# Will this change to a Trainium2 kernel pass its check?

The kernel runs 3 model parts in a row (persimmon, moonl, qwen317) on the 8 cores of one Trainium2 chip. It is written with Tile and Bass and kept as a source tree under src/, which a build step joins into one file. The check builds it, runs it in the instruction-level simulator with the race detector on, and compares the outputs with a reference. The source before the change passes.

## The change

~~~diff
--- a/src/common/attend.py
+++ b/src/common/attend.py
@@ -53,10 +53,10 @@
             yield self.output(self.late_banks)
     def scores(self, u):
         job, pe = self.job, self.job.pe
-        u.banks = self.score_banks.next()
-        u.pair = u.banks[0].pair
+        banks = self.score_banks.next()
+        u.pair, u.banks = banks[0].pair, banks if u.keys > 512 else banks[:1]
         job.touch(u.pair, job.mem.table16, *self.view.operands[0])
-        hold(pe, u.banks[0].free, u.banks[1].free, *self.view.score_marks(u.tile))
+        hold(pe, *(b.free for b in u.banks), *self.view.score_marks(u.tile))
         for start in range(0, u.keys, 512):
             stop = min(start + 512, u.keys)
             terms = self.view.score_terms(u.head, u.tile, slice(start, stop))
@@ -74,7 +74,8 @@
         maxed = job.V.tick(job.dve.tensor_reduce(top, s, AX.X, Op.max, negate=True))
         hold(job.act, maxed, u.probs.free)
         u.exped = job.A.tick(job.act.activation(u.p, s, Act.Exp, bias=top, accum_out=u.total))
-        u.banks[0].free = u.banks[1].free = u.exped
+        for bank in u.banks:
+            bank.free = u.exped
     def flip(self, u):
         job, dve, pe = self.job, self.job.dve, self.job.pe
         hold(dve, u.exped)
--- a/src/persimmon/norm_in.py
+++ b/src/persimmon/norm_in.py
@@ -22,7 +22,7 @@
     return job.V.tick(dve.tensor_scalar(out[:], x[:], mean, scale, Op.subtract, Op.mult))
 def flip_half(job, half, normed, banks):
     m = job.mem
-    src, out = getattr(m, f"normed{half}"), getattr(m, f"flipped{half}")
+    src, out = getattr(m, f"normed{half}"), getattr(m, f"firstT{half}")
     job.touch(src, m.norm_cols)
     hold(job.dve, job.norm_cols_ready)
     hold(job.act, job.norm_cols_ready)
--- a/src/persimmon/opening.py
+++ b/src/persimmon/opening.py
@@ -38,31 +38,34 @@
         marks = norm_in.arrange(self.job, half)
         if half:
             plan.load_weights(self.job, marks[-2:])
-            plan.load_bias_rows(self.job)
         self.flipped.update(dict.fromkeys(range(3 * half, 3 * half + 3), marks))
     def banks(self, t):
-        return (self.mem.banks[7], self.mem.banks[6]) if t == 5 else (self.mem.banks[t % 3], self.mem.banks[3 + t % 3])
+        return (self.mem.banks[t], self.mem.banks[3 + t]) if t < 3 else (self.mem.banks[1], self.mem.banks[3])
     def all(self, t):
         self.full[t] = project(self.job, t, self.flipped[t], *self.banks(t))
+    def quarter(self, t, i):
+        self.full[t] = project(self.job, t, self.flipped[t], *self.banks(t), range(4 * i, 4 * i + 4))
     def begin(self, t):
         self.sets[t] = self.rotation.begin(t, self.full[t], *self.banks(t))
     def finish(self, t):
         self.rotation.finish(self.sets[t])
     def flip(self, t, bank):
         self.rotation.flip(t, self.sets[t], self.mem.banks[bank])
-    def projections(self, tiles, vectors):
-        for t in tiles:
-            self.all(t)
-            if t == 0:
-                self.spread(vectors)
-            if t == 1:
-                self.arrange(1)
-            self.begin(t)
-            if t:
-                self.finish(t - 1)
-            if t > 1:
-                self.flip(t - 2, 6 + t % 2)
-    def close(self, bank):
-        tables.columns(self.job, self.mem.banks[bank])
-        self.job.result([self.mem.hT], [self.sets[5].flipped])
+    def projections(self, vectors):
+        self.arrange(0)
+        self.all(0)
+        self.spread(vectors)
+        self.begin(0)
+        self.all(1)
+        self.arrange(1)
+        self.begin(1)
+        self.finish(0)
+        self.all(2)
+        self.begin(2)
+        self.finish(1)
+        self.flip(0, 7)
+        tables.columns(self.job, self.mem.banks[6])
+    def close(self):
+        plan.load_bias_rows(self.job)
+        self.job.result([self.mem.hT], [self.full[5]])
 
--- a/src/persimmon/plan.py
+++ b/src/persimmon/plan.py
@@ -30,15 +30,15 @@
         put(f"squares{i}", (128, 8, 64), F32, 164864 + 2048 * i, (0, 0))
         put(f"crossed{i}", (128, 8, 32), F32, 168960 + 1024 * i, (0, 0))
         put(f"qkr{i}", (128, 512), BF16, 171008 + 1024 * i, (0, 0))
-        put(f"qk_sums{i}", (128, 16), F32, 192256 + 64 * i, (0, 0))
-    put("turn_a", (128, 6, 2, 64), F32, 186112, (0, 0))
-    put("turn_b", (128, 6, 2, 32), F32, 189184, (0, 0))
+        put(f"qk_sums{i}", (128, 16), F32, 180288 + 64 * i, (0, 1))
+    put("turn_a", (128, 6, 2, 64), F32, 206432, (0.5, 0.5))
+    put("turn_b", (128, 6, 2, 32), F32, 193536, (0.5, 0.5))
     put("angles", (128, 2, 6, 16), BF16, 177792, (0, 0))
     put("head_gain", (128, 2, 64), F32, 183744, (0, 0))
     put("small_rows", (1, 896), BF16, 184256, (0, 0))
     put("norm_cols16", (128, 2, 16), BF16, 179968, (0, 0))
     put("norm_cols", (128, 2, 16), F32, 180032, (0, 0))
-    put("qkv_bias", (128, 768), BF16, 190720, (0, 0))
+    put("qkv_bias", (128, 768), BF16, 195072, (0.5, 0.5))
     put("normed0", (48, 2048), BF16, 147456, (0, 0))
     put("normed1", (48, 2048), BF16, 173056, (0, 0))
     put("table32", (128, 560), F32, 181248, (0, 0))
@@ -50,15 +50,17 @@
     attend.place(mem, "p_", 173056, (1, 2))
     for i in range(3):
         put(f"send{i}", (128, 2048), BF16, 181248 + 4096 * i, (1, 10))
-    put("flipped0", (128, 16, 48), BF16, 193536, (0, 4))
-    put("flipped1", (128, 16, 48), BF16, 195072, (0, 4))
+    put("firstT0", (128, 16, 48), BF16, 193536, (0, 0))
+    put("firstT1", (128, 16, 48), BF16, 195072, (0, 0))
+    put("flipped0", (128, 16, 48), BF16, 193536, (1, 4))
+    put("flipped1", (128, 16, 48), BF16, 195072, (1, 4))
     put("rows0", (48, 2048), BF16, 196608, (0, 11))
     put("rows1", (48, 2048), BF16, 200704, (0, 11))
     for t, at in enumerate((39936, 45056, 124160, 173056, 98304, 102400)):
         put(f"page{t}", (128, 2048), BF16, at, (9, 9))
     put("table16", (128, 560), BF16, 204800, (0, 11))
     put("vec_cols", (128, 128), F32, 205920, (0, 11))
-    put("bias_rows", (33, 2048), BF16, 206432, (0, 7))
+    put("bias_rows", (33, 2048), BF16, 206432, (1, 7))
     put("ones", (33, 128), BF16, 211776, (0, 7))
     put("room", (128, 32), F32, 210528, (0, 11))
     put("room2", (128, 32), F32, 210656, (0, 11))
--- a/src/persimmon/program.py
+++ b/src/persimmon/program.py
@@ -2,38 +2,49 @@
 from src.persimmon import attention, middle, mlp
 from src.persimmon.opening import Opening
 def opening(job, vectors, projected):
-    m, x = job.mem, job.exchange
+    m, x, waiting = job.mem, job.exchange, []
+    def step():
+        done = next(steps)
+        if done:
+            job.result([done[1]], done[2])
+            waiting.append(done[:2])
     with x.block([m.first0[:], m.first1[:]], sends=2):
         with job.section():
             first = Opening(job)
             first.norm(0)
-        x.gather(m.first0[:], m.flipped0[:])
+        x.gather(m.first0[:], m.firstT0[:])
         with job.section():
             first.norm(1)
-        x.gather(m.first1[:], m.flipped1[:])
+        x.gather(m.first1[:], m.firstT1[:])
     with job.section():
-        first.arrange(0)
-        first.projections(range(5), vectors)
+        first.projections(vectors)
         steps = attention.begin(job).tiles(range(6), job.send_rows)
         advance(steps, 2)
-        first.all(5)
+        for t in (3, 4, 5):
+            for i in range(4):
+                first.quarter(t, i)
+                step()
+                if i == 0:
+                    first.flip(t - 2, 7)
+                if i == 1:
+                    first.finish(t - 1)
+            first.begin(t)
         projected(first.full[5])
-        first.begin(5)
-        advance(steps, 1)
-        first.finish(4)
-        first.flip(3, 7)
-        advance(steps, 2)
+        step()
         first.flip(4, 7)
-        advance(steps, 1)
+        step()
         first.finish(5)
-        advance(steps, 2)
+        step()
+        step()
         first.flip(5, 7)
-        first.close(7)
-    return first.own, steps
-def attention_and_up(job, own, steps, raised):
+        first.close()
+    return first.own, steps, waiting
+def attention_and_up(job, own, steps, waiting, raised):
     m, x = job.mem, job.exchange
     received = m.numbered("recv", range(6))
-    for t in range(6):
+    for t, rows in waiting:
+        x.scatter(received[t][:], rows[:])
+    for t in range(len(waiting), 6):
         if t == 4:
             with job.section():
                 advance(steps, 1)
--- a/src/persimmon/qkv.py
+++ b/src/persimmon/qkv.py
@@ -1,10 +1,11 @@
 from src.common.order import hold
 from src.persimmon.config import BLOCKS, COLS
-def project(job, t, flipped, qk_bank, v_bank):
+def project(job, t, flipped, qk_bank, v_bank, blocks=range(BLOCKS)):
     m, pe = job.mem, job.pe
     job.touch(m.hT, m.wqkv, qk_bank.pair, v_bank.pair)
-    hold(pe, qk_bank.free, v_bank.free)
-    for k in range(BLOCKS):
+    if blocks.start == 0:
+        hold(pe, qk_bank.free, v_bank.free)
+    for k in blocks:
         hold(pe, flipped[k])
         if k % 8 == 0:
             hold(pe, *job.wqkv_marks[k // 8])
--- a/src/schedule.py
+++ b/src/schedule.py
@@ -17,9 +17,9 @@
         moonl_plan.load_gate_up(job, [mark])
         moonl_plan.load_attention(job, [mark])
     with job.tc.manual_schedule():
-        own, steps = persimmon_program.opening(job, VECTORS, lambda mark: moonl_plan.load_projections(job, [mark]))
+        opened = persimmon_program.opening(job, VECTORS, lambda mark: moonl_plan.load_projections(job, [mark]))
         with job.exchange.block([t[:] for t in buffers], sends=35):
-            persimmon_program.attention_and_up(job, own, steps, raised)
+            persimmon_program.attention_and_up(job, *opened, raised)
             units, steps, projected = handover.down_and_entry(job, TILES)
             moonl_program.attention_and_middle(job, TILES, steps, ending.cover(job))
             ending.run(job, projected, units.read)
~~~

## Review

Nothing has been printed beyond the diff, which moves tiles in src/persimmon/plan.py and splits projections into quarters. This call is to find out which tiles lie where in src/persimmon/plan.py, with what phases, before the change.

~~~text
$ cat -n src/persimmon/plan.py | sed -n '1,80p'
1	import concourse.bass as bass
2	from src.common import attend
3	from src.common.arena import BF16, F32
4	EIGHT = ("core_a", "core_b", "hbm")
5	SHARDS = {
6	    **{f"persimmon_w_{n}": (None, EIGHT) for n in ("q", "k", "v", "up")},
7	    **{f"persimmon_b_{n}": (EIGHT,) for n in ("q", "k", "v", "up")},
8	    **{f"persimmon_w_{n}": (EIGHT, None) for n in ("o", "down")},
9	}
10	VECTORS = [f"persimmon_{n}" for n in ("g_m", "b_m", "b_up")]
11	def place(mem):
12	    put = mem.place
13	    put("first0", (128, 8, 16, 48), BF16, 0, (0, 0))
14	    put("first1", (128, 8, 16, 48), BF16, 12288, (0, 0))
15	    put("gathered0", (128, 8, 16, 48), BF16, 24576, (1, 4))
16	    put("gathered1", (128, 8, 16, 48), BF16, 36864, (1, 4))
17	    put("hT", (128, 16, 768), BF16, 24576, (0, 0))
18	    for i in range(6):
19	        put(f"recv{i}", (128, 2048), BF16, 4096 * i, (1, 11))
20	    put("wqkv", (128, 3, 16, 256), BF16, 49152, (0, 0))
21	    put("wup", (128, 16, 1024), BF16, 73728, (0, 4))
22	    put("wdn", (128, 8, 2048), BF16, 106496, (0, 6))
23	    put("wo", (128, 2, 2048), BF16, 139264, (0, 2))
24	    put("qkT", (128, 4, 768), BF16, 147456, (1, 2))
25	    put("v", (128, 6, 256), BF16, 153600, (0, 2))
26	    put("hidT", (128, 8, 6, 128), BF16, 139264, (3, 6))
27	    for i in range(2):
28	        put(f"qk{i}", (128, 8, 64), F32, 156672 + 2048 * i, (0, 0))
29	        put(f"turned{i}", (128, 8, 64), F32, 160768 + 2048 * i, (0, 0))
30	        put(f"squares{i}", (128, 8, 64), F32, 164864 + 2048 * i, (0, 0))
31	        put(f"crossed{i}", (128, 8, 32), F32, 168960 + 1024 * i, (0, 0))
32	        put(f"qkr{i}", (128, 512), BF16, 171008 + 1024 * i, (0, 0))
33	        put(f"qk_sums{i}", (128, 16), F32, 192256 + 64 * i, (0, 0))
34	    put("turn_a", (128, 6, 2, 64), F32, 186112, (0, 0))
35	    put("turn_b", (128, 6, 2, 32), F32, 189184, (0, 0))
36	    put("angles", (128, 2, 6, 16), BF16, 177792, (0, 0))
37	    put("head_gain", (128, 2, 64), F32, 183744, (0, 0))
38	    put("small_rows", (1, 896), BF16, 184256, (0, 0))
39	    put("norm_cols16", (128, 2, 16), BF16, 179968, (0, 0))
40	    put("norm_cols", (128, 2, 16), F32, 180032, (0, 0))
41	    put("qkv_bias", (128, 768), BF16, 190720, (0, 0))
42	    put("normed0", (48, 2048), BF16, 147456, (0, 0))
43	    put("normed1", (48, 2048), BF16, 173056, (0, 0))
44	    put("table32", (128, 560), F32, 181248, (0, 0))
45	    put("vec_rows", (128, 128), BF16, 183488, (0, 0))
46	    put("res0", (48, 2048), F32, 156672, (1, 5))
47	    put("res1", (48, 2048), F32, 164864, (1, 7))
48	    for i in range(2):
49	        put(f"relu{i}", (128, 384), F32, 151552 + 1536 * i, (3, 4))
50	    attend.place(mem, "p_", 173056, (1, 2))
51	    for i in range(3):
52	        put(f"send{i}", (128, 2048), BF16, 181248 + 4096 * i, (1, 10))
53	    put("flipped0", (128, 16, 48), BF16, 193536, (0, 4))
54	    put("flipped1", (128, 16, 48), BF16, 195072, (0, 4))
55	    put("rows0", (48, 2048), BF16, 196608, (0, 11))
56	    put("rows1", (48, 2048), BF16, 200704, (0, 11))
57	    for t, at in enumerate((39936, 45056, 124160, 173056, 98304, 102400)):
58	        put(f"page{t}", (128, 2048), BF16, at, (9, 9))
59	    put("table16", (128, 560), BF16, 204800, (0, 11))
60	    put("vec_cols", (128, 128), F32, 205920, (0, 11))
61	    put("bias_rows", (33, 2048), BF16, 206432, (0, 7))
62	    put("ones", (33, 128), BF16, 211776, (0, 7))
63	    put("room", (128, 32), F32, 210528, (0, 11))
64	    put("room2", (128, 32), F32, 210656, (0, 11))
65	    put("eps", (128, 2), F32, 210784, (0, 11))
66	def load_inputs(job):
67	    m, ins, load = job.mem, job.ins, job.stream.load
68	    job.touch(m.wqkv, m.norm_cols16)
69	    cols = ((j, ins[f"persimmon_{n}"].rearrange("(p k) -> p k", k=16)) for j, n in enumerate(("g_a", "b_a")))
70	    job.norm_cols_marks = [load(m.norm_cols16[:, j, :], src) for j, src in cols]
71	    job.wqkv_marks = [[], []]
72	    for part in range(2):
73	        for j, n in enumerate("qkv"):
74	            w = ins[f"persimmon_w_{n}"].rearrange("(p k) c -> p k c", k=16)
75	            ks = slice(8 * part, 8 * part + 8)
76	            job.wqkv_marks[part].append(load(m.wqkv[:, j, ks, :], w[:, ks, :]))
77	def load_rows(job, batch, angles):
78	    m, ins, at = job.mem, job.ins, 0
79	    job.touch(m.small_rows, m.angles)
80	    for n in ("b_q", "b_k", "b_v", "g_qn", "g_kn"):
~~~

The placement lines give offsets and phase pairs such as (0, 0), so sharing depends on how the pairs are read. This call is to find out what is in src/common and src/persimmon and where the place method lies.

~~~text
$ grep -rnE 'def (place|touch|result|section|block|gather|scatter|arrange|tiles|output|hold|tick|advance|flip|begin|next|numbered)\(' src
src/qwen317/plan.py:10:def place(mem):
src/qwen317/enter.py:29:def flip(job, normed, bank):
src/moonl/project.py:75:    def arrange(self, half):
src/moonl/plan.py:15:def place(mem):
src/moonl/enter.py:17:def flip(job, half, normed, ready, gain, banks):
src/moonl/attention.py:35:def begin(job, marks):
src/common/arena.py:19:    def place(self, name, shape, dtype, at, phases):
src/common/arena.py:32:    def numbered(self, name, numbers):
src/common/order.py:8:    def tick(self, inst):
src/common/order.py:12:def hold(engine, *marks):
src/common/order.py:19:    def next(self):
src/common/exchange.py:10:    def block(self, buffers, sends):
src/common/exchange.py:19:    def scatter(self, dst, src):
src/common/exchange.py:21:    def gather(self, dst, src):
src/common/job.py:19:    def section(self):
src/common/job.py:29:    def touch(self, *tensors):
src/common/job.py:34:    def result(self, tensors, marks):
src/common/attend.py:7:def place(mem, prefix, at, phases):
src/common/attend.py:13:def advance(steps, n):
src/common/attend.py:35:    def tiles(self, tiles, send):
src/common/attend.py:78:    def flip(self, u):
src/common/attend.py:111:    def output(self, banks):
src/persimmon/norm_in.py:33:def arrange(job, half):
src/persimmon/opening.py:37:    def arrange(self, half):
src/persimmon/opening.py:47:    def begin(self, t):
src/persimmon/opening.py:51:    def flip(self, t, bank):
src/persimmon/plan.py:11:def place(mem):
src/persimmon/attention.py:25:def begin(job):
src/persimmon/rotate.py:49:    def begin(self, t, full, qk_bank, v_bank):
src/persimmon/rotate.py:83:    def flip(self, t, s, bank):
src/build.py:181:    def place(name):
~~~

The grep puts place and numbered in src/common/arena.py at lines 19 and 32. This call is to find out how phase pairs such as (0.5, 0.5) decide when a place may be reused.

~~~text
$ cat -n src/common/arena.py | sed -n '1,75p'
1	from concourse import mybir
2	from src.common.order import Ring
3	F32, BF16 = mybir.dt.float32, mybir.dt.bfloat16
4	SIZE = {F32: 4, BF16: 2}
5	BASE = 16512
6	BYTES = 212736
7	class Bank:
8	    def __init__(self, pair, half):
9	        self.pair = pair
10	        self.f32 = pair[:, 512 * half : 512 * half + 512]
11	        self.b16 = self.f32.bitcast(BF16)
12	        self.free = None
13	class Arena:
14	    def __init__(self, nc):
15	        self.nc, self.placed, self.mem = nc, [], {}
16	        self.slab = nc.alloc_sbuf_tensor("slab", [128, BYTES], mybir.dt.uint8)
17	        self.pairs = [nc.alloc_psum_tensor(f"pair{i}", [128, 1024], F32) for i in range(4)]
18	        self.banks = [Bank(self.pairs[i // 2], i % 2) for i in range(8)]
19	    def place(self, name, shape, dtype, at, phases):
20	        size = SIZE[dtype]
21	        for n in shape[1:]:
22	            size *= n
23	        assert at % 32 == 0 and at + size <= BYTES, (name, at, size)
24	        for other, lo, hi, first, last in self.placed:
25	            apart = at >= hi or lo >= at + size or phases[0] > last or first > phases[1]
26	            assert apart, f"{name} at {at}+{size} meets {other} at {lo}..{hi}"
27	        self.placed.append((name, at, at + size, *phases))
28	        self.mem[name] = self.nc.alloc_sbuf_tensor_at(name, list(shape), dtype, offset=BASE + at)
29	        return self.mem[name]
30	    def __getattr__(self, name):
31	        return self.__dict__["mem"][name]
32	    def numbered(self, name, numbers):
33	        return [self.mem[f"{name}{i}"] for i in numbers]
34	    def ring(self, *numbers):
35	        return Ring(self.banks[i] for i in numbers)
~~~

The grep also puts touch, result and section in src/common/job.py. This call is to find out how a section orders tile releases and what a touch or a result waits for.

~~~text
$ cat -n src/common/job.py | sed -n '1,75p'
1	from contextlib import contextmanager
2	from src.common.arena import Arena
3	from src.common.exchange import Exchange
4	from src.common.order import Clock, hold
5	from src.common.stream import Stream
6	class Job:
7	    def __init__(self, tc, ins, outs):
8	        self.tc, self.nc, self.ins, self.outs = tc, tc.nc, ins, outs
9	        nc = tc.nc
10	        self.pe, self.dve, self.act, self.pool, self.sp = nc.tensor, nc.vector, nc.scalar, nc.gpsimd, nc.sync
11	        self.P, self.V, self.A, self.G = (Clock(tc, f"{n}_count") for n in ("pe", "dve", "act", "pool"))
12	        self.mem = Arena(nc)
13	        self.early, self.late = tc.alloc_semaphore("section_open"), tc.alloc_semaphore("section_result")
14	        self.stream = Stream(self, depth=12)
15	        self.exchange = Exchange(self)
16	        self.rank, self.rank_on_act = self.sp.partition_id(), self.act.partition_id()
17	        self.done, self.results = None, []
18	    @contextmanager
19	    def section(self):
20	        self.done, self.results = {(self.early, 1): [], (self.late, 1): []}, []
21	        with self.tc.tile_critical(done=self.done):
22	            self.pe.nop().then_inc(self.early, 1)
23	            yield
24	            hold(self.pool, *self.results)
25	            self.pool.nop().then_inc(self.late, 1)
26	        self.done = None
27	    def send_rows(self, tile):
28	        return getattr(self.mem, f"send{tile % 3}")
29	    def touch(self, *tensors):
30	        listed = self.done[self.early, 1]
31	        for t in tensors:
32	            if all(t.name != x.name for x in listed):
33	                listed.append(t[:])
34	    def result(self, tensors, marks):
35	        self.done[self.late, 1] += [t[:] for t in tensors]
36	        self.results += marks
~~~

The grep puts advance, tiles, flip and output in src/common/attend.py. This call is to find out what each step of the tiles generator issues, and which banks it holds, before the change.

~~~text
$ cat -n src/common/attend.py | sed -n '1,80p'
1	from concourse import mybir
2	from src.common.arena import BF16, F32
3	from src.common.order import Ring, Slot, hold
4	from src.common.warm import keep
5	Op, Act = mybir.AluOpType, mybir.ActivationFunctionType
6	AX = mybir.AxisListType
7	def place(mem, prefix, at, phases):
8	    for i in range(2):
9	        mem.place(f"{prefix}probs{i}", (128, 768), BF16, at + 1536 * i, phases)
10	        mem.place(f"{prefix}probsT{i}", (128, 768), BF16, at + 3072 + 1536 * i, phases)
11	        mem.place(f"{prefix}mixT{i}", (128, 256), BF16, at + 6144 + 512 * i, phases)
12	    mem.place(f"{prefix}soft_room", (128, 8), F32, at + 7168, phases)
13	def advance(steps, n):
14	    for _ in range(n):
15	        assert next(steps) is None
16	def finish(steps):
17	    while (done := next(steps)) is None:
18	        pass
19	    return done
20	class Unit:
21	    def __init__(self, tile, head):
22	        self.tile, self.head, self.keys = tile, head, 128 * (tile + 1)
23	class Attention:
24	    def __init__(self, job, view):
25	        m = job.mem
26	        self.job, self.view = job, view
27	        self.score_banks = Ring([m.banks[0:2], m.banks[2:4]])
28	        self.flip_banks, self.mix_bank = m.ring(4, 5), m.banks[6]
29	        self.out_banks, self.late_banks = m.ring(7), m.ring(7, 0, 1, 2, 3)
30	        pair = lambda name: Ring([Slot(getattr(m, f"{view.prefix}{name}{i}")) for i in range(2)])
31	        self.probs, self.flips, self.mixes = pair("probs"), pair("probsT"), pair("mixT")
32	        self.room = getattr(m, f"{view.prefix}soft_room")
33	        self.rooms = Ring([self.room[:, 2 * i : 2 * i + 2] for i in range(4)])
34	        self.chunks, self.copies = [], []
35	    def tiles(self, tiles, send):
36	        units = [Unit(t, h) for t in tiles for h in range(self.view.heads)]
37	        n = len(units)
38	        for i in range(-2, n + 1):
39	            keep(self.job, self.out_banks.items[0], self.view.fillers.get(i, 0))
40	            if i + 2 < n:
41	                self.scores(units[i + 2])
42	            if 0 <= i + 1 < n:
43	                self.soften(units[i + 1])
44	            if 0 <= i < n:
45	                self.flip(units[i])
46	            if i >= 1:
47	                self.mix(units[i - 1])
48	            done = [self.output(self.out_banks) for _ in range(min(self.view.chunks_a_step, len(self.chunks)))]
49	            if i >= 1 and units[i - 1].head == self.view.heads - 1:
50	                self.collect(units[i - 1], send(units[i - 1].tile))
51	            yield done[-1] if done else None
52	        while self.chunks:
53	            yield self.output(self.late_banks)
54	    def scores(self, u):
55	        job, pe = self.job, self.job.pe
56	        u.banks = self.score_banks.next()
57	        u.pair = u.banks[0].pair
58	        job.touch(u.pair, job.mem.table16, *self.view.operands[0])
59	        hold(pe, u.banks[0].free, u.banks[1].free, *self.view.score_marks(u.tile))
60	        for start in range(0, u.keys, 512):
61	            stop = min(start + 512, u.keys)
62	            terms = self.view.score_terms(u.head, u.tile, slice(start, stop))
63	            for j, (q, k) in enumerate(terms):
64	                ends = stop < u.keys and j == len(terms) - 1
65	                pe.matmul(u.pair[:, start:stop], q, k, start=j == 0, stop=ends)
66	        u.scored = job.P.tick(pe.matmul(u.pair[:, u.keys - 128 : u.keys], job.ident, job.causal, start=False, stop=True))
67	    def soften(self, u):
68	        job = self.job
69	        u.probs, room = self.probs.next(), self.rooms.next()
70	        top, u.total = room[:, 0:1], room[:, 1:2]
71	        job.touch(u.pair, self.room, u.probs.t)
72	        u.p, s = u.probs.t[:, : u.keys], u.pair[:, : u.keys]
73	        hold(job.dve, u.scored)
74	        maxed = job.V.tick(job.dve.tensor_reduce(top, s, AX.X, Op.max, negate=True))
75	        hold(job.act, maxed, u.probs.free)
76	        u.exped = job.A.tick(job.act.activation(u.p, s, Act.Exp, bias=top, accum_out=u.total))
77	        u.banks[0].free = u.banks[1].free = u.exped
78	    def flip(self, u):
79	        job, dve, pe = self.job, self.job.dve, self.job.pe
80	        hold(dve, u.exped)
~~~

The grep puts begin and flip of the rotation in src/persimmon/rotate.py, which the quarter loop now interleaves with attention steps. This call is to find out what begin, finish and flip of the rotation wait for, and which tiles and banks they touch.

~~~text
$ cat -n src/persimmon/rotate.py | sed -n '1,80p'
1	from concourse import mybir
2	from src.common.norms import inverse_root
3	from src.common.order import Ring, hold
4	from src.persimmon.config import EPS, HEAD, SCALE, TILES, TURN
5	Op, Act = mybir.AluOpType, mybir.ActivationFunctionType
6	AX = mybir.AxisListType
7	PARTS = ((slice(0, TURN), slice(TURN, 2 * TURN), -1.0), (slice(TURN, 2 * TURN), slice(0, TURN), 1.0))
8	def spread_rows(job, landed, angles_landed, banks):
9	    m, pe = job.mem, job.pe
10	    job.touch(m.ones, m.small_rows, m.qkv_bias, m.head_gain, *(b.pair for b in banks))
11	    job.ones_ready = job.V.tick(job.dve.memset(m.ones[:], 1.0))
12	    hold(pe, job.ones_ready, landed)
13	    pe.matmul(banks[0].f32, m.ones[:1, :], m.small_rows[:, :512], start=True, stop=True)
14	    full = job.P.tick(pe.matmul(banks[1].f32[:, :384], m.ones[:1, :], m.small_rows[:, 512:], start=True, stop=True))
15	    hold(job.dve, full)
16	    banks[0].free = job.V.tick(job.dve.tensor_copy(m.qkv_bias[:, :512], banks[0].f32))
17	    hold(job.act, full)
18	    job.act.activation(m.qkv_bias[:, 512:], banks[1].f32[:, :256], Act.Copy)
19	    gains = m.head_gain[:].rearrange("p j e -> p (j e)")
20	    banks[1].free = job.A.tick(job.act.activation(gains, banks[1].f32[:, 256:384], Act.Copy))
21	    job.spread_marks = [banks[0].free, banks[1].free]
22	    job.angles_landed = angles_landed
23	def tables(job):
24	    m, pool, G = job.mem, job.pool, job.G
25	    job.touch(m.turn_a, m.turn_b, m.angles, m.head_gain)
26	    hold(pool, *job.spread_marks, job.angles_landed)
27	    cos, sin = m.angles[:, 0], m.angles[:, 1]
28	    for j, scale in ((0, SCALE), (1, 1.0)):
29	        every = lambda cut: m.head_gain[:, j, cut].unsqueeze(1).broadcast_to([128, TILES, cut.stop - cut.start])
30	        rest = slice(2 * TURN, HEAD)
31	        for to, other, sign in PARTS:
32	            pool.tensor_tensor(m.turn_a[:, :, j, to], cos, every(to), Op.mult)
33	            last = G.tick(pool.tensor_tensor(m.turn_b[:, :, j, to], sin, every(other), Op.mult))
34	            hold(pool, last)
35	            last = G.tick(pool.tensor_scalar(m.turn_b[:, :, j, to], m.turn_b[:, :, j, to], sign * scale, None, Op.mult))
36	        last = G.tick(pool.tensor_copy(m.turn_a[:, :, j, rest], every(rest)))
37	        if scale != 1.0:
38	            hold(pool, last)
39	            last = G.tick(pool.tensor_scalar(m.turn_a[:, :, j, :], m.turn_a[:, :, j, :], scale, None, Op.mult))
40	    job.turn_ready = last
41	class Scratch:
42	    def __init__(self, m, i):
43	        self.qk, self.turned, self.squares = (getattr(m, f"{n}{i}") for n in ("qk", "turned", "squares"))
44	        self.crossed, self.qkr, self.sums = (getattr(m, f"{n}{i}") for n in ("crossed", "qkr", "qk_sums"))
45	        self.squared = self.reduced = self.summed = self.flipped = self.ready = None
46	class Rotation:
47	    def __init__(self, job):
48	        self.job, self.sets = job, Ring([Scratch(job.mem, i) for i in range(2)])
49	    def begin(self, t, full, qk_bank, v_bank):
50	        job, m, s = self.job, self.job.mem, self.sets.next()
51	        dve, act, pool = job.dve, job.act, job.pool
52	        job.touch(m.qkv_bias, m.v, m.turn_a, m.turn_b, qk_bank.pair, v_bank.pair)
53	        job.touch(s.qk, s.turned, s.squares, s.crossed)
54	        hold(dve, full, s.squared, s.summed, *job.spread_marks)
55	        flat = s.qk[:].rearrange("p h e -> p (h e)")
56	        qk = qk_bank.free = job.V.tick(dve.tensor_tensor(flat, qk_bank.f32, m.qkv_bias[:, :512], Op.add))
57	        hold(act, qk, s.reduced)
58	        s.squared = job.A.tick(act.activation(s.squares[:], s.qk[:], Act.Square))
59	        v_bank.free = job.V.tick(dve.tensor_tensor(m.v[:, t, :], v_bank.f32[:, :256], m.qkv_bias[:, 512:], Op.add))
60	        job.v_marks[t] = v_bank.free
61	        four = lambda ap: ap.rearrange("p (j h) e -> p j h e", j=2)
62	        spread = lambda ap: ap.unsqueeze(2).broadcast_to([128, 2, 4, ap.shape[-1]])
63	        hold(pool, qk, job.turn_ready, s.ready)
64	        turned = job.G.tick(pool.tensor_tensor(four(s.turned[:]), four(s.qk[:]), spread(m.turn_a[:, t]), Op.mult))
65	        for to, other, _ in PARTS:
66	            crossed = four(s.crossed[:, :, to])
67	            last = job.G.tick(pool.tensor_tensor(crossed, four(s.qk[:, :, other]), spread(m.turn_b[:, t, :, to]), Op.mult))
68	        hold(pool, turned, last)
69	        both = s.turned[:, :, : 2 * TURN]
70	        s.summed = job.G.tick(pool.tensor_tensor(both, both, s.crossed[:], Op.add))
71	        return s
72	    def finish(self, s):
73	        job, dve = self.job, self.job.dve
74	        sums, scale = s.sums[:, :8], s.sums[:, 8:]
75	        job.touch(s.sums, s.qkr, s.squares, s.turned)
76	        hold(dve, s.squared)
77	        s.reduced = job.V.tick(dve.tensor_reduce(sums, s.squares[:], AX.X, Op.add))
78	        ready = inverse_root(job, scale, sums, 1.0 / HEAD, EPS, s.reduced)
79	        hold(dve, ready, s.summed, s.flipped)
80	        out = s.qkr[:].rearrange("p (h e) -> p h e", h=8)
~~~

The diff changes project to accept a block range and to skip bank holds after the first quarter. This call is to find out how the rest of src/persimmon/qkv.py starts, stops and ticks the accumulation.

~~~text
$ cat -n src/persimmon/qkv.py | sed -n '1,50p'
1	from src.common.order import hold
2	from src.persimmon.config import BLOCKS, COLS
3	def project(job, t, flipped, qk_bank, v_bank):
4	    m, pe = job.mem, job.pe
5	    job.touch(m.hT, m.wqkv, qk_bank.pair, v_bank.pair)
6	    hold(pe, qk_bank.free, v_bank.free)
7	    for k in range(BLOCKS):
8	        hold(pe, flipped[k])
9	        if k % 8 == 0:
10	            hold(pe, *job.wqkv_marks[k // 8])
11	        rows, first, last = m.hT[:, k, 128 * t : 128 * t + 128], k == 0, k == BLOCKS - 1
12	        pe.matmul(qk_bank.f32, rows, m.wqkv[:, 0:2, k, :], start=first, stop=last)
13	        end = pe.matmul(v_bank.f32[:, :COLS], rows, m.wqkv[:, 2, k, :], start=first, stop=last)
14	    return job.P.tick(end)
~~~

The tail of the plan file holds load_weights and load_bias_rows; the diff moves the call of the latter from arrange to close. This call is to find out what those loads wait for and which tiles they write.

~~~text
$ cat -n src/persimmon/plan.py | sed -n '66,140p'
66	def load_inputs(job):
67	    m, ins, load = job.mem, job.ins, job.stream.load
68	    job.touch(m.wqkv, m.norm_cols16)
69	    cols = ((j, ins[f"persimmon_{n}"].rearrange("(p k) -> p k", k=16)) for j, n in enumerate(("g_a", "b_a")))
70	    job.norm_cols_marks = [load(m.norm_cols16[:, j, :], src) for j, src in cols]
71	    job.wqkv_marks = [[], []]
72	    for part in range(2):
73	        for j, n in enumerate("qkv"):
74	            w = ins[f"persimmon_w_{n}"].rearrange("(p k) c -> p k c", k=16)
75	            ks = slice(8 * part, 8 * part + 8)
76	            job.wqkv_marks[part].append(load(m.wqkv[:, j, ks, :], w[:, ks, :]))
77	def load_rows(job, batch, angles):
78	    m, ins, at = job.mem, job.ins, 0
79	    job.touch(m.small_rows, m.angles)
80	    for n in ("b_q", "b_k", "b_v", "g_qn", "g_kn"):
81	        src = ins[f"persimmon_{n}"].rearrange("(o c) -> o c", o=1)
82	        batch.load(m.small_rows[:, at : at + src.shape[1]], src)
83	        at += src.shape[1]
84	    for j, n in enumerate(("cos", "sin")):
85	        angles.load(m.angles[:, j], ins[f"persimmon_{n}"].rearrange("(t p) c -> p t c", p=128))
86	def load_weights(job, after):
87	    m, ins, load = job.mem, job.ins, job.stream.load
88	    job.touch(m.wo, m.wup, m.wdn)
89	    wo = ins["persimmon_w_o"].rearrange("(k p) c -> p k c", p=128)
90	    job.wo_marks = [load(m.wo[:, k, :], wo[:, k, :], after) for k in range(2)]
91	    wup = ins["persimmon_w_up"].rearrange("(k p) c -> p k c", p=128)
92	    job.wup_marks = [load(m.wup[:, 4 * k : 4 * k + 4, :], wup[:, 4 * k : 4 * k + 4, :]) for k in range(4)]
93	    wdn = ins["persimmon_w_down"].rearrange("(k p) c -> p k c", p=128)
94	    job.wdn_marks = [load(m.wdn[:, 2 * k : 2 * k + 2, :], wdn[:, 2 * k : 2 * k + 2, :]) for k in range(4)]
95	def load_own_rows(job, half, j, batch):
96	    rows, first = getattr(job.mem, f"rows{half}"), job.rank if batch.engine is job.sp else job.rank_on_act
97	    row = first * 16 + 128 * (3 * half + j)
98	    batch.load(rows[16 * j : 16 * j + 16, :], job.ins["persimmon_x"][bass.ds(row, 16), :])
99	def load_bias_rows(job):
100	    job.touch(job.mem.bias_rows)
101	    job.bias_row_marks = []
102	    for row, n in ((0, "b_o"), (32, "b_down")):
103	        b = job.ins[f"persimmon_{n}"].rearrange("(o c) -> o c", o=1)
104	        job.bias_row_marks.append(job.stream.load(job.mem.bias_rows[row : row + 1, :], b))
~~~

Loads go through the stream, and load_bias_rows moves to the end of the section. This call is to find out how src/common/stream.py queues loads, counts them and reuses semaphores.

~~~text
$ cat -n src/common/stream.py | sed -n '1,70p'
1	from src.common.order import Mark, hold
2	class Stream:
3	    def __init__(self, job, depth):
4	        self.job, self.depth, self.count = job, depth, 0
5	        self.sems = [job.tc.alloc_semaphore(f"load{i}") for i in range(depth)]
6	    def load(self, dst, src, after=()):
7	        sp, lap, sem = self.job.sp, self.count // self.depth, self.sems[self.count % self.depth]
8	        if lap:
9	            sp.wait_ge(sem, 16 * lap)
10	        hold(sp, *after)
11	        sp.dma_start(dst, src).then_inc(sem, 16)
12	        self.count += 1
13	        return Mark(sem, 16 * lap + 16)
14	class Batch:
15	    def __init__(self, job, engine, name):
16	        self.engine, self.sem, self.count = engine, job.tc.alloc_semaphore(name), 0
17	    def load(self, dst, src):
18	        self.engine.dma_start(dst, src).then_inc(self.sem, 16)
19	        self.count += 1
20	    def landed(self):
21	        return Mark(self.sem, 16 * self.count)
~~~

The printed part of src/persimmon/rotate.py stops at line 80 inside finish. This call is to find out what finish ticks and what flip waits for, above all the bank mark and the marks of qkT.

~~~text
$ cat -n src/persimmon/rotate.py | sed -n '79,110p'
79	        hold(dve, ready, s.summed, s.flipped)
80	        out = s.qkr[:].rearrange("p (h e) -> p h e", h=8)
81	        spread = scale.unsqueeze(2).broadcast_to([128, 8, HEAD])
82	        s.ready = job.V.tick(dve.tensor_tensor(out, s.turned[:], spread, Op.mult))
83	    def flip(self, t, s, bank):
84	        job, m, pe = self.job, self.job.mem, self.job.pe
85	        job.touch(m.qkT, m.table16, bank.pair, s.qkr)
86	        hold(pe, s.ready, bank.free)
87	        for j in range(4):
88	            last = pe.transpose(bank.b16[:, 128 * j : 128 * j + 128], s.qkr[:, 128 * j : 128 * j + 128], job.ident)
89	        s.flipped = job.P.tick(last)
90	        hold(job.act, s.flipped)
91	        src = bank.b16[:, :512].rearrange("p (j i) -> p j i", j=4)
92	        bank.free = job.A.tick(job.act.activation(m.qkT[:, :, 128 * t : 128 * t + 128], src, Act.Copy))
93	        job.qkT_marks[t] = bank.free
~~~

bias_rows now follows moonl load_projections on the stream. This call is to find out how many loads that is and whether any waits on more than the mark of project.

~~~text
$ cat -n src/moonl/plan.py | sed -n '10,85p'
10	    "moonl_w_gate": (None, EIGHT),
11	    "moonl_w_up": (None, EIGHT),
12	    "moonl_w_down": (EIGHT, None),
13	}
14	VECTORS = [f"moonl_{n}" for n in ("g_a", "g_c", "g_m")]
15	def place(mem):
16	    put = mem.place
17	    put("tokens0", (128, 8, 12, 48), BF16, 24576, (5, 9))
18	    put("tokens1", (128, 8, 12, 32), BF16, 33792, (5, 9))
19	    put("latent0", (128, 8, 4, 48), BF16, 39936, (5, 7))
20	    put("latent1", (128, 8, 4, 32), BF16, 43008, (5, 7))
21	    put("v2", (128, 5, 256), BF16, 45056, (7, 8))
22	    put("krT", (128, 5, 128), BF16, 47616, (7, 8))
23	    put("wq2", (128, 12, 384), BF16, 49152, (1, 7))
24	    put("wkv", (128, 12, 448), BF16, 58368, (1, 7))
25	    put("wlift", (128, 3, 512), BF16, 69120, (1, 7))
26	    put("wgu", (128, 12, 1024), BF16, 73728, (5, 9))
27	    put("wo2", (128, 2, 1536), BF16, 98304, (5, 8))
28	    put("wdn2", (128, 4, 1536), BF16, 139264, (7, 10))
29	    put("qnT", (128, 2, 5, 128), BF16, 151552, (7, 8))
30	    put("knT", (128, 2, 5, 128), BF16, 154112, (7, 8))
31	    put("hid2T", (128, 4, 5, 128), BF16, 151552, (9, 10))
32	    put("res20", (48, 1536), F32, 156672, (8, 11))
33	    put("res21", (32, 1536), F32, 164864, (8, 11))
34	    attend.place(mem, "m_", 173056, (8, 8))
35	    put("own0", (128, 12, 48), BF16, 193536, (5, 10))
36	    put("ownlat0", (128, 4, 48), BF16, 194688, (5, 10))
37	    put("own1", (128, 12, 32), BF16, 195072, (5, 10))
38	    put("ownlat1", (128, 4, 32), BF16, 195840, (5, 10))
39	    put("entry_normed", (48, 1536), BF16, 156672, (6, 7))
40	    put("middle_normed", (48, 1536), BF16, 130048, (8, 9))
41	    put("lat32", (48, 128), F32, 104448, (5, 7))
42	    put("latn", (48, 512), BF16, 104960, (5, 7))
43	    put("room3", (128, 8), F32, 210816, (5, 11))
44	    put("own_angles", (48, 2, 2, 32), BF16, 210848, (1, 7))
45	    put("angles2", (128, 2, 5, 32), BF16, 211104, (1, 7))
46	    put("odd_flag", (128, 1), F32, 211744, (0, 8))
47	    put("qrT", (128, 5, 128), BF16, 122880, (7, 8))
48	    put("wide_angles", (128, 2, 5, 128), BF16, 176896, (5, 7))
49	    put("latp", (128, 3, 5, 128), BF16, 173056, (7, 7))
50	    put("qt", (128, 384), F32, 135424, (7, 7))
51	    put("qx", (128, 384), F32, 136960, (7, 7))
52	    put("qraw", (128, 384), BF16, 138496, (7, 7))
53	    put("yrows0", (48, 1536), BF16, 103424, (10, 11))
54	    put("yrows1", (32, 1536), BF16, 177152, (10, 11))
55	    for t in range(5):
56	        put(f"leaf{t}", (128, 1536), BF16, 90112 + 3072 * (t - 3) if t > 2 else 139264 + 3072 * t, (10, 11) if t > 2 else (11, 11))
57	    for i in range(2):
58	        put(f"turn2_{i}", (128, 5, 128), F32, 124160 + 2560 * i, (7, 7))
59	        put(f"silu{i}", (128, 384), F32, 134144 + 1536 * i, (9, 9))
60	def load_projections(job, after):
61	    m, ins, load = job.mem, job.ins, job.stream.load
62	    job.touch(m.wq2, m.wkv, m.wlift, m.angles2, m.own_angles, m.odd_flag)
63	    odd = job.rank % 2
64	    by_block = lambda name: ins[f"moonl_{name}"].rearrange("(k p) c -> p k c", p=128)
65	    job.wkv_mark = load(m.wkv[:], by_block("w_kv"), after)
66	    job.wq2_marks = []
67	    for h in range(2):
68	        for first, width, at in ((0, 128, 128 * h), (128, 64, 256 + 64 * h)):
69	            src = by_block("w_q")[:, :, bass.ds(odd * 192 + (192 * h + first), width)]
70	            job.wq2_marks.append(load(m.wq2[:, :, at : at + width], src, after))
71	    job.wlift_mark = load(m.wlift[:], by_block("w_lift")[:, :, bass.ds(odd * 256, 512)], after)
72	    job.angle2_marks = []
73	    for j, n in enumerate(("cos", "sin")):
74	        src = ins[f"moonl_{n}"]
75	        job.angle2_marks.append(load(m.angles2[:, j], src.rearrange("(t p) c -> p t c", p=128)))
76	        for t in range(5):
77	            half, at = t // 3, 16 * (t % 3)
78	            own = src[bass.ds(job.rank * 16 + 128 * t, 16), :]
79	            job.angle2_marks.append(load(m.own_angles[at : at + 16, half, j, :], own))
80	    flags = job.nc.inline_tensor(np.repeat(np.array([[1.0], [0.0]], np.float32), 128, axis=1), name="odd_flags")
81	    job.flag_mark = load(m.odd_flag[:], flags[bass.ds(odd, 1), :].rearrange("o p -> p o"))
82	def load_attention(job, after):
83	    m, odd = job.mem, job.rank % 2
84	    job.touch(m.wo2)
85	    wo = job.ins["moonl_w_o"][bass.ds(odd * 128, 256), :].rearrange("(k p) c -> p k c", p=128)
~~~

This call is to find out every place in src that waits on SP or ticks Pool.

~~~text
$ grep -rnE 'sp\.wait|hold\((job\.)?sp|G\.tick|job\.sp\b|pool\.wait|hold\((job\.)?pool' src
src/qwen317/finish.py:10:    job.quarters_cleared = job.G.tick(pool.memset(m.x3_quarters[:], 0.0))
src/qwen317/finish.py:49:        job.sp.dma_start(job.outs[2][:, cut], job.mem.y2[rows, :])
src/qwen317/prepare.py:27:    hold(pool, *job.small3_marks)
src/qwen317/prepare.py:33:            last = G.tick(pool.tensor_tensor(b, m.gain3[:, j, other], m.angles3[:, 1, :], Op.mult))
src/qwen317/prepare.py:34:            hold(pool, last)
src/qwen317/prepare.py:36:            job.turn3_ready = G.tick(pool.tensor_scalar(b, b, sign, None, Op.mult))
src/qwen317/prepare.py:40:    hold(pool, *after)
src/qwen317/prepare.py:42:    job.cleared = job.G.tick(pool.memset(m.spread_p[:], 0.0))
src/moonl/project.py:9:    hold(pool, *job.angle2_marks)
src/moonl/project.py:14:            job.widened = job.G.tick(pool.tensor_scalar(dst, m.angles2[:, j], sign, None, Op.mult))
src/moonl/attention.py:32:    hold(job.pool, job.wo2_mark, job.flag_mark)
src/moonl/attention.py:34:    job.wo2_ready = job.G.tick(job.pool.tensor_scalar(rows, rows, m.odd_flag[:], None, mybir.AluOpType.mult))
src/common/stream.py:7:        sp, lap, sem = self.job.sp, self.count // self.depth, self.sems[self.count % self.depth]
src/common/stream.py:9:            sp.wait_ge(sem, 16 * lap)
src/common/stream.py:10:        hold(sp, *after)
src/common/exchange.py:42:            self.job.sp.dma_start(out[128 * t : 128 * t + 16, :], rows)
src/common/exchange.py:43:            self.job.sp.dma_start(out[128 * t + 16 : 128 * t + 128, :], page[16:, :])
src/persimmon/opening.py:12:        batches = [Batch(job, engine, f"own_rows{half}") for half, engine in enumerate((job.sp, job.act))]
src/persimmon/plan.py:96:    rows, first = getattr(job.mem, f"rows{half}"), job.rank if batch.engine is job.sp else job.rank_on_act
src/persimmon/rotate.py:26:    hold(pool, *job.spread_marks, job.angles_landed)
src/persimmon/rotate.py:33:            last = G.tick(pool.tensor_tensor(m.turn_b[:, :, j, to], sin, every(other), Op.mult))
src/persimmon/rotate.py:34:            hold(pool, last)
src/persimmon/rotate.py:35:            last = G.tick(pool.tensor_scalar(m.turn_b[:, :, j, to], m.turn_b[:, :, j, to], sign * scale, None, Op.mult))
src/persimmon/rotate.py:36:        last = G.tick(pool.tensor_copy(m.turn_a[:, :, j, rest], every(rest)))
src/persimmon/rotate.py:38:            hold(pool, last)
src/persimmon/rotate.py:39:            last = G.tick(pool.tensor_scalar(m.turn_a[:, :, j, :], m.turn_a[:, :, j, :], scale, None, Op.mult))
src/persimmon/rotate.py:63:        hold(pool, qk, job.turn_ready, s.ready)
src/persimmon/rotate.py:64:        turned = job.G.tick(pool.tensor_tensor(four(s.turned[:]), four(s.qk[:]), spread(m.turn_a[:, t]), Op.mult))
src/persimmon/rotate.py:67:            last = job.G.tick(pool.tensor_tensor(crossed, four(s.qk[:, :, other]), spread(m.turn_b[:, t, :, to]), Op.mult))
src/persimmon/rotate.py:68:        hold(pool, turned, last)
src/persimmon/rotate.py:70:        s.summed = job.G.tick(pool.tensor_tensor(both, both, s.crossed[:], Op.add))
~~~

The grep of src shows that SP waits through the stream's lap count and its after marks. Left open is whether the detector reports an unordered pair that does not meet in time. Does the bias_rows load over turn_a fail the check?

## Verdict

1. The change puts turn_a (206432 to 209504) on the bytes of bias_rows (206432 to 210528) on partitions 0 to 32, and moves load_bias_rows to close, in the same section. Arena phases enter the overlap assertion in place, which adds no wait.
2. Before, turn_a lay at 186112, apart from bias_rows, so that load needed no wait.
3. Now the bias_rows loads follow load_projections on SP. Its after mark is full[5], a PE tick; stream.py adds only waits for loads twelve earlier. The printed holds on SP name no Pool tick.
4. rotate.py line 64 has Pool read turn_a[:, 5] after full[5] and a DVE add. Finish(5) and flip(5) carry that read's completion to DVE and PE, not to SP. The DMA write and Pool read are unordered, on partitions 0 and 32.
5. Banks 1 and 3: project holds their free marks in the first quarter, and tile 4 scores hold both banks. Closed.
6. Open: how the detector judges timing. Step 4 weighs most; likely reported as a data race.

Forecast: data race.

## The check

~~~text
tile_stack_persimmon_moonl_qwen317.py: 43 modules, 1893 lines
E   concourse.bass_interp.WorkerRaceCondition: Worker process crashed during simulation: 1 (exit code 1), 2 (exit code 1), 3 (exit code 1), 4 (exit code 1), 5 (exit code 1), 6 (exit code 1), 7 (exit code 1), 8 (exit code 1)
E   Worker 1 raised bass_rust.RaceCondition: Single-core race (core 0)
E   WRITE(timed_kernel/bias_rows_168) without proper synchronization with prior op READ(timed_kernel/turn_a_128) which is Pool instruction #41, but this WRITE is only synchronized with Pool instructions through #40. The current op is SDMA packets on HWDGE queue of SP (qSPDynamicHW) engines 0 (#40 on engine 0).
E   Prior Instruction I-1411 :  PL TensorTensor wait:S[dve_count]>=83 out=[dt.float32@timed_kernel/turned1_123_set:[[512, 128], [1, 512]]] in=[dt.float32@timed_kernel/qk1_122_set:[[512, 128], [1, 512]], dt.float32@timed_kernel/turn_a_128_set+640:[[768, 128], [64, 2], [0, 4], [1, 64]]] op=AluOpType.mult  update:S[pool_count]++1 layer=timed_kernel
E   Current Instruction I-1665 :  SP DMACopy wait:S[load1]>=48 out=[dt.bfloat16@timed_kernel/bias_rows_168_set:[[2048, 1], [1, 2048]]] in=[dt.bfloat16@persimmon_b_o_set:[[2048, 1], [1, 2048]]] queue=qSPDynamicHW mode=Copy oob_is_err=True cce_op=AluOpType.bypass single_packet=False ant_dge_precooked=True  update:S[load1]+=16 layer=timed_kernel
E   Prior READ AP: PhysicalAccessPattern(ap=[[768, 128], [64, 2], [0, 4], [1, 64]], offset=640, dtype=dt.float32, dynamic_ap_info=None, memref='timed_kernel/turn_a_128', memsetref='timed_kernel/turn_a_128_set', shape_register=None, bass_ap=None)
E   Current WRITE AP: PhysicalAccessPattern(ap=[[2048, 1], [1, 2048]], offset=0, dtype=dt.bfloat16, dynamic_ap_info=None, memref='timed_kernel/bias_rows_168', memsetref='timed_kernel/bias_rows_168_set', shape_register=None, bass_ap=None)
E   Shadow view of prior READ:635
E   Shadow view of current WRITE:716
E   Prior Instruction Traceback:
E     File "test_sim_stack_persimmon_moonl_qwen317.py", line 1161, in test_tile_stack_persimmon_moonl_qwen317
E       _rtest()
E     File "test_sim_stack_persimmon_moonl_qwen317.py", line 867, in test_tile_stack_persimmon_moonl_qwen317
E       _ret = tile_stack_persimmon_moonl_qwen317_kernel(tc, ins, outs)
E     File "src/main.py:9, in tile_stack_persimmon_moonl_qwen317_kernel
E       schedule__run(common_job__Job(tc, ins, outs))
E     File "src/schedule.py:20, in schedule__run
E       opened = persimmon_program__opening(job, schedule__VECTORS, lambda mark: moonl_plan__load_projections(job, [mark]))
E     File "src/persimmon/program.py:31, in persimmon_program__opening
E       first.begin(t)
E     File "src/persimmon/opening.py:49, in begin
E       self.sets[t] = self.rotation.begin(t, self.full[t], *self.banks(t))
E     File "src/persimmon/rotate.py:64, in begin
E       turned = job.G.tick(pool.tensor_tensor(four(s.turned[:]), four(s.qk[:]), spread(m.turn_a[:, t]), persimmon_rotate__Op.mult))
E   Current Instruction Traceback:
E     File "test_sim_stack_persimmon_moonl_qwen317.py", line 1161, in test_tile_stack_persimmon_moonl_qwen317
E       _rtest()
E     File "test_sim_stack_persimmon_moonl_qwen317.py", line 867, in test_tile_stack_persimmon_moonl_qwen317
E       _ret = tile_stack_persimmon_moonl_qwen317_kernel(tc, ins, outs)
E     File "src/main.py:9, in tile_stack_persimmon_moonl_qwen317_kernel
E       schedule__run(common_job__Job(tc, ins, outs))
E     File "src/schedule.py:20, in schedule__run
E       opened = persimmon_program__opening(job, schedule__VECTORS, lambda mark: moonl_plan__load_projections(job, [mark]))
E     File "src/persimmon/program.py:40, in persimmon_program__opening
E       first.close()
E     File "src/persimmon/opening.py:69, in close
E       persimmon_plan__load_bias_rows(self.job)
E     File "src/persimmon/plan.py:106, in persimmon_plan__load_bias_rows
E       job.bias_row_marks.append(job.stream.load(job.mem.bias_rows[row : row + 1, :], b))
E     File "src/common/stream.py:11, in load
E       sp.dma_start(dst, src).then_inc(sem, 16)
E   caused by RuntimeError: in instruction I-1665: OpDebugInfo(OpDebugInfoData { op_name: None, tensorizer_id: None, filename: Some("tile_stack_persimmon_moonl_qwen317.py"), lineno: Some(119), bass_funcname: Some("common_stream__Stream.load"), kernel_name: Some("test_tile_stack_persimmon_moonl_qwen317:timed_kernel"), 
E   (The other workers' errors are in this exception's `raised`, and on stderr.)
1 failed
~~~

## Finding the cause

The run answered the open question: RaceCondition names the bias_rows write on SP, which close sets off through load_bias_rows, and the Pool read of turn_a at rotate.py line 64. Does a wait on the Pool mark summed of tile 5, handed to both bias_rows loads, let the check pass?

The message names a WRITE of bias_rows by an SP DMA, unsynchronized with a READ of turn_a by Pool instruction #41, from begin(t) at rotate.py line 64, writing turned1, so an odd tile. Element offset 640 is tile 5, since a tile has 2 x 64 elements. The new plan.py puts turn_a at 206432, on bytes of bias_rows on partitions 0 to 32, and the new close in opening.py loads bias_rows behind load_projections. That load waits on load1 at 48, and SP had earlier waited on full[5], a PE tick that precedes the Pool read. The DMA was synchronized with Pool through #40 only. The changed place of turn_a, with the load in close lacking a wait for Pool, set it off. The mark summed of tile 5 is ticked by Pool after it waits for turned and crossed.

~~~diff
--- a/src/persimmon/opening.py
+++ b/src/persimmon/opening.py
@@ -66,6 +66,6 @@
         self.flip(0, 7)
         tables.columns(self.job, self.mem.banks[6])
     def close(self):
-        plan.load_bias_rows(self.job)
+        plan.load_bias_rows(self.job, [self.sets[5].summed])
         self.job.result([self.mem.hT], [self.full[5]])
 
--- a/src/persimmon/plan.py
+++ b/src/persimmon/plan.py
@@ -98,10 +98,10 @@
     rows, first = getattr(job.mem, f"rows{half}"), job.rank if batch.engine is job.sp else job.rank_on_act
     row = first * 16 + 128 * (3 * half + j)
     batch.load(rows[16 * j : 16 * j + 16, :], job.ins["persimmon_x"][bass.ds(row, 16), :])
-def load_bias_rows(job):
+def load_bias_rows(job, after):
     job.touch(job.mem.bias_rows)
     job.bias_row_marks = []
     for row, n in ((0, "b_o"), (32, "b_down")):
         b = job.ins[f"persimmon_{n}"].rearrange("(o c) -> o c", o=1)
-        job.bias_row_marks.append(job.stream.load(job.mem.bias_rows[row : row + 1, :], b))
+        job.bias_row_marks.append(job.stream.load(job.mem.bias_rows[row : row + 1, :], b, after))
 
~~~

The check likely passes: SP waits for the Pool tick of tile 5 before either bias_rows load, and Pool reads turn_a for all earlier tiles before that tick in its own order. The remaining doubt is a further race that the first one hid, likely at a later section edge.

~~~text
tile_stack_persimmon_moonl_qwen317.py: 43 modules, 1893 lines
Relative error of output 0 in the simulator: 3.856e-03
Relative error of output 1 in the simulator: 5.331e-03
Relative error of output 2 in the simulator: 5.075e-03
1 passed
~~~

The fix was run again with one part left out at a time (lines of the changed kernel):
- src/persimmon/opening.py:69: needed; without it: E   TypeError: persimmon_plan__load_bias_rows() missing 1 required positional argument: 'after'
- src/persimmon/plan.py:101: needed; without it: E   TypeError: persimmon_plan__load_bias_rows() takes 1 positional argument but 2 were given
- src/persimmon/plan.py:106: needed; without it: E   concourse.bass_interp.WorkerRaceCondition: Worker process crashed during simulation: 1 (exit code 1), 2 (exit code 1), 3 (exit code 1), 4 (exit code 1), 5 (exit code 1), 6 (exit code 1), 7 (exit c

## Why

In src/persimmon/plan.py the change puts turn_a at 206432, on bytes of bias_rows on partitions 0 to 32, and in src/persimmon/opening.py close issues the bias_rows loads on SP's queue with no Pool mark. In the failed run, RaceCondition names the bias_rows write against Pool's read of turn_a (instruction #41, src/persimmon/rotate.py line 64); the write was synchronized with Pool only through #40. Handing both loads the Pool mark summed of tile 5 made the check pass, and leaving that out at plan.py:106 ended in WorkerRaceCondition again. No run separates the two loads, or the new place from the later load.

In these runs, the bias_rows loads, handed no Pool mark, passed while turn_a lay on other bytes and failed once it shared theirs; handed a Pool mark behind the reads, they passed there.

Read before the verdict: src/persimmon/plan.py:1-80, src/common/arena.py:1-75, src/common/job.py:1-75, src/common/attend.py:1-80, src/persimmon/rotate.py:1-80, src/persimmon/qkv.py:1-50, src/persimmon/plan.py:66-140, src/common/stream.py:1-70, src/persimmon/rotate.py:79-110, src/moonl/plan.py:10-85.
